# Will this change to a Trainium2 kernel pass its check?

The kernel runs 3 model parts in a row (pe, gru, lumina) on the 8 cores of one Trainium2 chip. It is written with Tile and Bass and kept as a source tree under src/, which a build step joins into one file. The check builds it, runs it in the instruction-level simulator with the race detector on, and compares the outputs with a reference. The source before the change passes.

## The change

~~~diff
--- a/src/lumina/enter.py
+++ b/src/lumina/enter.py
@@ -43,7 +43,7 @@
     return angles.spread(k, [(sb.l_angn[:, i], out[:, :].rearrange("p (c s b) -> p s c b", s=2, b=16)) for i, out in enumerate((sb.l_cosT, sb.l_sinT))])
 def blank_rows(k):
     k.pool.after(k.pool, k.pool.n)
-    k.pool.mark(k.nc.gpsimd.memset(k.sb.l_mix[64:128, 1], 0.0))
+    return k.pool.mark(k.nc.gpsimd.memset(k.sb.l_mix[64:128, 1], 0.0))
 def blank(k):
     nc, sb = k.nc, k.sb
     k.pool.after(k.pe, k.down_done)
--- a/src/lumina/plan.py
+++ b/src/lumina/plan.py
@@ -64,7 +64,7 @@
     ("l_y", V0 + 29696, (P, 12, 32), BF, "l_down", "end"),
     ("l_yn", V0 + 30464, (32, 1536), BF, "l_down", "end"),
 )
-AFTER_TRUNK = ("l_recv", "l_h2all", "l_PT", "l_lnr", "l_rl", "l_m2", "l_send", "l_x2", "l_x2b", "l_c", "l_sq2", "l_rstd", "l_h2", "l_hid", "l_sg", "l_c2", "l_y", "l_yn", "g_yT")
+AFTER_TRUNK = ("l_h2all", "l_x2", "l_x2b", "l_c", "l_sq2", "l_rstd", "l_h2", "l_hid", "l_sg", "l_c2", "l_y", "l_yn", "g_yT")
 def trunk_use(rows):
     return [row[0] for row in rows if row[0] not in AFTER_TRUNK]
 HEADS_USE = ("k_mats", "k_minus", "pe_y0", "g_hT", "g_w_o", "g_b_o", "g_yT", "l_qa", "l_ka", "l_va", "l_m2", "l_PT", "l_lnr", "l_rl", "l_mix", "l_w_o", "l_send", "l_recv")
--- a/src/schedule.py
+++ b/src/schedule.py
@@ -35,7 +35,7 @@
         mlp.output_chunk(k, y, 7, *last_product())
         k.pe.after(k.act, narrow)
         project.seed(k, folded, (1,))
-        enter.blank_rows(k)
+        blanks = enter.blank_rows(k)
         k.x.arrived(k.pool, "nall")
         y0.send(k, 0, 128, sb.pe_y0n[:, 0, 0:896], (k.act, wide))
         y0.send(k, 128, 32, sb.pe_y0n[0:32, 1, 0:896], (k.act, narrow))
@@ -44,8 +44,8 @@
         turns, v = project.run(k, folded, angles.mark, ones, lambda: marks.extend(mlp.last_rows(k, y, banks.of("rows0_last"))))
         y0_last.send(k, 0, 128, sb.pe_y0n[:, 0, 896:1024], (k.act, marks[0]))
         y0_last.send(k, 128, 32, sb.pe_y0n[0:32, 1, 896:1024], (k.act, marks[1]))
-    early = gru.Early(k, g)
-    with passage(k, "heads", plan.HEADS_USE):
+        early = gru.Early(k, g)
+        k.pe.after(k.pool, blanks)
         lumina.weigh_heads(k, turns, v, early)
     def send_early():
         mark = early.rows()
~~~

## Review

The diff drops the passage named "heads" in src/schedule.py, so weigh_heads moves into the trunk's passage, and a new wait k.pe.after(k.pool, blanks) appears. From the hunks in src/schedule.py: what surrounds that passage in src/schedule.py and what follows it?

~~~text
$ cat -n src/schedule.py | sed -n '1,75p'
1	from concourse import mybir
2	from src.common import banks, tables
3	from src.common.results import Rows
4	from src.common.sections import passage
5	from src.common.warm import warm
6	from src.gru import layer as gru
7	from src.gru.output import rows as rows_of
8	from src.lumina import enter, fold, plan, project
9	from src.lumina import layer as lumina
10	from src.lumina import mlp as mlp_of_lumina
11	from src.pe import layer as pe
12	from src.pe import mlp
13	def run(k):
14	    with k.tc.manual_schedule(engines={mybir.EngineType.SP}):
15	        stages(k)
16	def stages(k):
17	    sb = k.sb
18	    y0, y0_last, y1 = Rows(k, "y0", 160, 896), Rows(k, "y0_last", 160, 128), Rows(k, "y1", 96, 768)
19	    y2 = [Rows(k, "y2a", 32, 768), Rows(k, "y2b", 32, 768)]
20	    with passage(k, "trunk", plan.trunk_use(sb.rows), (), (y0, y0_last, y1)):
21	        y, last_product, entry, angles = pe.run(k)
22	        angles.spread(k)
23	        ones, folded, y0_rows = enter.blank(k), fold.Fold(k), mlp.RowsOf(k, y, banks.of("rows0"))
24	        g, late = gru.run(k, entry, lambda: lumina.prefetch_late(k), folded, angles.make)
25	        x, free = enter.norm_and_send(k, g, late, lambda: y0_rows.turn(range(3)))
26	        folded.scale()
27	        folded.weights()
28	        last = rows_of(k, sb.l_xT[:, 0:6], (k.dve, x), banks.of("rows1_late"), sb.g_y1[:, 1], k.act)
29	        y0_rows.turn(range(3, 7))
30	        wide, narrow = y0_rows.copy(slice(0, 896))
31	        for line, mark in free:
32	            k.pe.after(line, mark)
33	        project.seed(k, folded, (0,))
34	        k.pe.after(k.act, last)
35	        mlp.output_chunk(k, y, 7, *last_product())
36	        k.pe.after(k.act, narrow)
37	        project.seed(k, folded, (1,))
38	        enter.blank_rows(k)
39	        k.x.arrived(k.pool, "nall")
40	        y0.send(k, 0, 128, sb.pe_y0n[:, 0, 0:896], (k.act, wide))
41	        y0.send(k, 128, 32, sb.pe_y0n[0:32, 1, 0:896], (k.act, narrow))
42	        y1.send(k, 64, 32, sb.g_y1[0:32, 1], (k.act, last))
43	        marks = []
44	        turns, v = project.run(k, folded, angles.mark, ones, lambda: marks.extend(mlp.last_rows(k, y, banks.of("rows0_last"))))
45	        y0_last.send(k, 0, 128, sb.pe_y0n[:, 0, 896:1024], (k.act, marks[0]))
46	        y0_last.send(k, 128, 32, sb.pe_y0n[0:32, 1, 896:1024], (k.act, marks[1]))
47	    early = gru.Early(k, g)
48	    with passage(k, "heads", plan.HEADS_USE):
49	        lumina.weigh_heads(k, turns, v, early)
50	    def send_early():
51	        mark = early.rows()
52	        warm(k, banks.of("warm_wo2"), 7)
53	        k.x.arrived(k.pool, "att1")
54	        y1.send(k, 0, 64, sb.g_y1[0:64, 0], mark)
55	    with passage(k, "middle", plan.MIDDLE_USE, (y0, y0_last, y1)):
56	        x2 = lumina.middle(k, x, send_early)
57	        for out in (y0, y0_last, y1):
58	            out.arrived(k, k.sp)
59	        k.x.arrived(k.sp, "h2b")
60	        warm(k, banks.of("warm_wo2"), 12)
61	        tables.use(k, tables.SILU)
62	    y0.store(k, k.outs[0], 10, slice(0, 896))
63	    y0_last.store(k, k.outs[0], 10, slice(896, 1024))
64	    y1.store(k, k.outs[1], 6)
65	    with passage(k, "tail", plan.TAIL_USE, y2[:1], y2[1:]):
66	        mlp_of_lumina.run(k, x2, lambda part, rows, ready: y2[part].send(k, 0, 32, rows, ready))
67	        k.x.departed(k.pool, k.x.sent)
68	        y2[0].arrived(k, k.sp)
69	    y2[0].store(k, k.outs[2], 2, slice(0, 768))
70	    with passage(k, "last", (), y2[1:]):
71	        y2[1].arrived(k, k.sp)
72	    y2[1].store(k, k.outs[2], 2, slice(768, 1536), (k.nc.sync, k.nc.scalar))
~~~

Lines 47-49 of src/schedule.py showed early made outside the passages and weigh_heads alone inside "heads"; line 20 gives "trunk" the rows of plan.trunk_use. From the import at line 4 of src/schedule.py: what does a passage do on entry and exit, and so what guard falls away with "heads"?

~~~text
$ cat -n src/common/sections.py | sed -n '1,60p'
1	from contextlib import contextmanager
2	@contextmanager
3	def passage(k, name, uses, rows=(), sends=()):
4	    lines = (k.pe, k.act, k.dve, k.pool) if uses else ()
5	    done = {(r.got, 1): [r.buf[:, :, :]] for r in rows}
6	    if uses:
7	        fin = k.tc.alloc_semaphore(f"fin_{name}")
8	        done[fin, len(lines)] = [*k.sb.whole(uses), *(r.buf[:, :, :] for r in sends)]
9	    with k.tc.tile_critical(name=name, done=done):
10	        yield
11	        for line in lines:
12	            line.after(line, line.n)
13	            line.e.nop().then_inc(fin, 1)
~~~

From the hunk in src/lumina/plan.py, where l_recv, l_PT, l_lnr, l_rl, l_m2 and l_send leave AFTER_TRUNK: at which offsets do these tiles lie, which rows share their bytes, and what lifetimes do the table rows give them?

~~~text
$ cat -n src/lumina/plan.py | sed -n '1,80p'
1	from src.common.names import BF, F32, P
2	from src.pe.plan import A0, W_DN
3	W0 = 68608
4	V0 = 4096
5	L0, L1 = A0, A0 + 29184 + 18048
6	ROWS = (
7	    ("l_w_qkv", W0, (P, 12, 576), BF, "down", "l_qkv"),
8	    ("l_w_o", W0 + 13824, (P, 2, 1536), BF, "down", "l_wo"),
9	    ("l_w_mod", W_DN + 32768, (P, 12, 1152), BF, "att", "wo"),
10	    ("l_w_gate", W0 + 47616, (P, 12, 512), BF, "gru", "l_ff"),
11	    ("l_w_up", W0 + 59904, (P, 12, 512), BF, "gru", "l_ff"),
12	    ("l_w_down", W0 + 72192, (P, 4, 1536), BF, "gru", "l_down"),
13	    ("l_silu", 3264, (P, 12), BF, "start", "wo"),
14	    ("l_modown", 3296, (P, 9), F32, "start", "gru"),
15	    ("l_mod", 3360, (P, 8, 9), F32, "start", "end"),
16	    ("l_g1", 3648, (P, 12), F32, "start", "end"),
17	    ("l_g2", 3712, (P, 12), F32, "start", "end"),
18	    ("l_th", 3776, (P, 12), F32, "start", "gru"),
19	    ("l_c0", 3872, (P, 12), F32, "start", "gru"),
20	    ("l_nT", L0 + 25856, (P, 6, 32), BF, "l_in", "l_in"),
21	    ("l_cx", L0 + 26240, (P, 6, 32), F32, "l_in", "l_in"),
22	    ("l_sqx", L0 + 27008, (P, 6, 32), BF, "l_in", "l_in"),
23	    ("l_rx", L0 + 27392, (P, 2, 32), F32, "l_in", "l_in"),
24	    ("l_nall", L0 + 7680, (P, 8, 6, 32), BF, "up", "l_qkv"),
25	    ("l_sh", 3936, (P, 12), BF, "start", "end"),
26	    ("l_brow", W0 + 22272, (P, 576), BF, "gru", "l_qkv"),
27	    ("l_f0", L0 + 5120, (P, 576), F32, "gru", "l_in"),
28	    ("l_f1", L0 + 10752, (P, 576), F32, "gru", "l_in"),
29	    ("l_f2", L0 + 13056, (P, 576), F32, "gru", "l_in"),
30	    ("l_f3", L0 + 15360, (P, 576), F32, "gru", "l_in"),
31	    ("l_f4", L0 + 52480, (P, 576), F32, "gru", "l_in"),
32	    ("l_f5", W0 + 19968, (P, 576), F32, "gru", "l_in"),
33	    ("l_xT", L1, (P, 12, 32), BF, "l_in", "l_wo"),
34	    ("l_angx", W0 + 84480, (P, 8, 2, 32, 2), BF, "gru", "l_in"),
35	    ("l_angn", L0 + 7424, (P, 2, 2, 32), BF, "up", "l_in"),
36	    ("l_cosT", W0 + 86784, (P, 256), BF, "gru", "l_qkv"),
37	    ("l_sinT", W0 + 87296, (P, 256), BF, "gru", "l_qkv"),
38	    ("l_recv", V0, (P, 8, 384), BF, "l_in", "l_down"),
39	    ("l_h2all", V0 + 6144, (P, 8, 12, 32), BF, "l_in", "l_ff"),
40	    ("l_sq", V0 + 18432, (P, 3, 256), BF, "l_qkv", "l_qkv"),
41	    ("l_rs", V0 + 19968, (P, 3, 256), F32, "l_qkv", "l_qkv"),
42	    ("l_ln", V0 + 23040, (P, 3, 256), F32, "l_qkv", "l_qkv"),
43	    ("l_qg", V0 + 26112, (P, 3, 256), BF, "l_qkv", "l_qkv"),
44	    ("l_t1", V0 + 27648, (P, 3, 256), BF, "l_qkv", "l_qkv"),
45	    ("l_t2", V0 + 29184, (P, 3, 256), BF, "l_qkv", "l_qkv"),
46	    ("l_qa", W_DN + 19456, (P, 3, 256), BF, "gru", "l_att"),
47	    ("l_ka", W_DN + 20992, (P, 3, 256), BF, "gru", "l_att"),
48	    ("l_va", W_DN + 22528, (P, 2, 3, 128), BF, "gru", "l_att"),
49	    ("l_PT", V0 + 35328, (P, 3, 2, 256), BF, "l_att", "l_att"),
50	    ("l_lnr", V0 + 38400, (P, 2, 256), F32, "l_att", "l_att"),
51	    ("l_rl", V0 + 40448, (P, 2, 256), F32, "l_att", "l_att"),
52	    ("l_m2", V0 + 42496, (P, 6), BF, "l_att", "l_att"),
53	    ("l_mix", V0 + 42528, (P, 2, 256), BF, "l_in", "l_wo"),
54	    ("l_send", V0 + 43552, (P, 8, 12, 32), BF, "l_wo", "l_down"),
55	    ("l_x2", V0 + 18432, (P, 12, 32), F32, "l_wo", "l_down"),
56	    ("l_x2b", V0 + 19968, (P, 12, 32), BF, "l_wo", "l_wo"),
57	    ("l_c", V0 + 20736, (P, 12, 32), F32, "l_wo", "l_wo"),
58	    ("l_sq2", V0 + 22272, (P, 12, 32), BF, "l_wo", "l_wo"),
59	    ("l_rstd", V0 + 23040, (P, 2, 32), F32, "l_wo", "l_wo"),
60	    ("l_h2", V0 + 23296, (P, 12, 32), BF, "l_wo", "l_wo"),
61	    ("l_hid", V0 + 24064, (P, 4, 256), BF, "l_ff", "l_down"),
62	    ("l_sg", V0 + 26112, (P, 2, 256), F32, "l_ff", "l_ff"),
63	    ("l_c2", V0 + 28160, (P, 12, 32), F32, "l_down", "l_down"),
64	    ("l_y", V0 + 29696, (P, 12, 32), BF, "l_down", "end"),
65	    ("l_yn", V0 + 30464, (32, 1536), BF, "l_down", "end"),
66	)
67	AFTER_TRUNK = ("l_recv", "l_h2all", "l_PT", "l_lnr", "l_rl", "l_m2", "l_send", "l_x2", "l_x2b", "l_c", "l_sq2", "l_rstd", "l_h2", "l_hid", "l_sg", "l_c2", "l_y", "l_yn", "g_yT")
68	def trunk_use(rows):
69	    return [row[0] for row in rows if row[0] not in AFTER_TRUNK]
70	HEADS_USE = ("k_mats", "k_minus", "pe_y0", "g_hT", "g_w_o", "g_b_o", "g_yT", "l_qa", "l_ka", "l_va", "l_m2", "l_PT", "l_lnr", "l_rl", "l_mix", "l_w_o", "l_send", "l_recv")
71	MIDDLE_USE = ("k_mats", "k_eps", "g_yT", "g_y1", "l_mod", "l_g2", "l_recv", "l_x2", "l_xT", "l_x2b", "l_c", "l_sq2", "l_rstd", "l_h2", "l_h2all")
72	TAIL_USE = (
73	    "k_mats", "l_mod", "l_recv", "l_x2", "l_h2all", "l_w_gate", "l_w_up", "l_w_down", "l_sg", "l_hid", "l_send", "l_c2", "l_y", "l_yn",
74	)
~~~

Sections lines 3-13 showed that a passage whose uses are not empty ends with each of pe, act, dve and pool waiting for itself and adding to fin; plan.py lines 67-70 showed g_yT still left out of the trunk list though HEADS_USE names it. From weigh_heads in src/schedule.py line 49 and the tiles l_PT and l_m2: which engines read and write them, behind which waits?

~~~text
$ cat -n src/lumina/attention.py | sed -n '1,75p'
1	from src.common import banks, softmax
2	from src.common.names import ACT, AXIS, P
3	from src.lumina.config import HEADS, SCALE, TILES, TOKENS
4	BANKS_MAX, BANKS_ROW, BANKS_SCORE, BANKS_OUT = (banks.of(n) for n in ("l_max", "l_row", "l_score", "l_out"))
5	def run(k, turns, v, beside, idle):
6	    nc, sb = k.nc, k.sb
7	    maxima, rows, probs, done = {}, {}, {}, {}
8	    turns[2].hold(k.pe)
9	    k.pe.after(k.act, v)
10	    for h in range(HEADS):
11	        ps = sb.bank(BANKS_MAX[h])
12	        for t in range(TILES):
13	            inst = nc.tensor.matmul(ps[:, t * TOKENS : (t + 1) * TOKENS], lhsT=sb.l_qa[:, h, t * P : (t + 1) * P], rhs=sb.l_ka[:, h], start=True, stop=True)
14	        k.dve.after(k.pe, k.pe.mark(inst))
15	        maxima[h] = k.dve.mark(nc.vector.reduce_max(out=sb.l_m2[:, 2 * h : 2 * h + 2], in_=ps.rearrange("p (t n) -> p t n", t=TILES), axis=AXIS.X))
16	    ring = softmax.Pass(BANKS_ROW)
17	    for h in range(HEADS):
18	        copier = (k.act, k.act, k.dve)[h]
19	        rows[h] = copier, softmax.max_rows(k, sb.l_m2[:, 2 * h : 2 * h + 2], maxima[h], TILES, ring, sb.l_qa[64:65, h], copier)
20	    for h in range(HEADS):
21	        ps = sb.bank(BANKS_SCORE[h])
22	        k.pe.after(*rows[h])
23	        for t in range(TILES):
24	            inst = nc.tensor.matmul(ps[:, t * TOKENS : (t + 1) * TOKENS], lhsT=sb.l_ka[:, h, t * P : (t + 1) * P], rhs=sb.l_qa[:, h], start=True, stop=True)
25	        k.act.after(k.pe, k.pe.mark(inst))
26	        probs[h] = k.act.mark(nc.scalar.activation(out=sb.l_PT[:, h].rearrange("p t n -> p (t n)"), in_=ps, func=ACT.Exp, scale=SCALE))
27	    for h in range(HEADS):
28	        k.pe.after(k.dve, maxima[h])
29	        beside(h)
30	        for t in range(TILES):
31	            done[h] = softmax.value_unit(k, sb.bank(BANKS_OUT[h])[:, 0:TOKENS], sb.l_va[:, t, h], sb.l_PT[:, h, t], probs[h], t == 0, t == TILES - 1)
32	    idle()
33	    mixed = {}
34	    for group in ((0, 1), (2,)):
35	        slot = group[0] // 2
36	        for h in group:
37	            mine, sums = softmax.halves(h == 1)
38	            k.act.after(k.pe, done[h])
39	            inst = softmax.log(k, sb.l_lnr[mine, slot], sb.bank(BANKS_OUT[h])[sums, 0:TOKENS])
40	        k.act.chain(inst)
41	        rows = slice(0, 64 * len(group))
42	        k.dve.after(k.act, k.act.mark(softmax.inverse(k, sb.l_rl[rows, slot], sb.l_lnr[rows, slot])))
43	        for h in group:
44	            mine = softmax.halves(h == 1)[0]
45	            k.dve.after(k.pe, done[h])
46	            mixed[h] = k.dve.mark(nc.vector.tensor_mul(sb.l_mix[mine, h // 2], sb.bank(BANKS_OUT[h])[mine, 0:TOKENS], sb.l_rl[mine, slot]))
47	    return mixed
~~~

Besides the barrier, tiles that join the trunk list may need a placement or a first write. From g_yT, l_mix, l_PT, l_lnr, l_rl, l_m2 and l_send in the plan.py hunk and from Early in src/schedule.py: which lines in src/ name these tiles, Early, weigh_heads and whole?

~~~text
$ grep -rnE 'g_yT|l_mix|l_PT\b|l_lnr|l_rl\b|l_m2|class Early|def weigh_heads|def whole|l_send|fin_' src
src/gru/layer.py:35:class Early:
src/gru/layer.py:45:        self.kept = k.act.mark(k.nc.scalar.copy(k.sb.g_yT[:, :, :], self.part.banks[0]))
src/gru/layer.py:48:        return k.act, output.rows(k, k.sb.g_yT[:, :, :], (k.act, self.kept), banks.of("rows1_early"), k.sb.g_y1[:, 0], k.act)
src/gru/plan.py:24:    ("g_yT", A0 + 17664, (P, 6, 64), BF, "gru", "l_wo"),
src/common/arena.py:28:    def whole(self, names):
src/common/sections.py:7:        fin = k.tc.alloc_semaphore(f"fin_{name}")
src/lumina/reduce.py:7:    dst, src = k.sb.l_send[:, :, m], ps.rearrange("p (s t) -> p s t", t=OWN)
src/lumina/reduce.py:18:            k.x.scatter(f"{key}{i}", dst, k.sb.l_send[:, :, chunks].rearrange("p s m t -> p s (m t)"), (k.pool, behind))
src/lumina/output.py:18:        return nc.tensor.matmul(banks_of(m), lhsT=w, rhs=sb.l_mix[:, chunk], start=chunk == 0, stop=chunk == 1)
src/lumina/layer.py:15:def weigh_heads(k, turns, v, early):
src/lumina/plan.py:49:    ("l_PT", V0 + 35328, (P, 3, 2, 256), BF, "l_att", "l_att"),
src/lumina/plan.py:50:    ("l_lnr", V0 + 38400, (P, 2, 256), F32, "l_att", "l_att"),
src/lumina/plan.py:51:    ("l_rl", V0 + 40448, (P, 2, 256), F32, "l_att", "l_att"),
src/lumina/plan.py:52:    ("l_m2", V0 + 42496, (P, 6), BF, "l_att", "l_att"),
src/lumina/plan.py:53:    ("l_mix", V0 + 42528, (P, 2, 256), BF, "l_in", "l_wo"),
src/lumina/plan.py:54:    ("l_send", V0 + 43552, (P, 8, 12, 32), BF, "l_wo", "l_down"),
src/lumina/plan.py:67:AFTER_TRUNK = ("l_recv", "l_h2all", "l_PT", "l_lnr", "l_rl", "l_m2", "l_send", "l_x2", "l_x2b", "l_c", "l_sq2", "l_rstd", "l_h2", "l_hid", "l_sg", "l_c2", "l_y", "l_yn", "g_yT")
src/lumina/plan.py:70:HEADS_USE = ("k_mats", "k_minus", "pe_y0", "g_hT", "g_w_o", "g_b_o", "g_yT", "l_qa", "l_ka", "l_va", "l_m2", "l_PT", "l_lnr", "l_rl", "l_mix", "l_w_o", "l_send", "l_recv")
src/lumina/plan.py:71:MIDDLE_USE = ("k_mats", "k_eps", "g_yT", "g_y1", "l_mod", "l_g2", "l_recv", "l_x2", "l_xT", "l_x2b", "l_c", "l_sq2", "l_rstd", "l_h2", "l_h2all")
src/lumina/plan.py:73:    "k_mats", "l_mod", "l_recv", "l_x2", "l_h2all", "l_w_gate", "l_w_up", "l_w_down", "l_sg", "l_hid", "l_send", "l_c2", "l_y", "l_yn",
src/lumina/enter.py:46:    k.pool.mark(k.nc.gpsimd.memset(k.sb.l_mix[64:128, 1], 0.0))
src/lumina/attention.py:15:        maxima[h] = k.dve.mark(nc.vector.reduce_max(out=sb.l_m2[:, 2 * h : 2 * h + 2], in_=ps.rearrange("p (t n) -> p t n", t=TILES), axis=AXIS.X))
src/lumina/attention.py:19:        rows[h] = copier, softmax.max_rows(k, sb.l_m2[:, 2 * h : 2 * h + 2], maxima[h], TILES, ring, sb.l_qa[64:65, h], copier)
src/lumina/attention.py:26:        probs[h] = k.act.mark(nc.scalar.activation(out=sb.l_PT[:, h].rearrange("p t n -> p (t n)"), in_=ps, func=ACT.Exp, scale=SCALE))
src/lumina/attention.py:31:            done[h] = softmax.value_unit(k, sb.bank(BANKS_OUT[h])[:, 0:TOKENS], sb.l_va[:, t, h], sb.l_PT[:, h, t], probs[h], t == 0, t == TILES - 1)
src/lumina/attention.py:39:            inst = softmax.log(k, sb.l_lnr[mine, slot], sb.bank(BANKS_OUT[h])[sums, 0:TOKENS])
src/lumina/attention.py:42:        k.dve.after(k.act, k.act.mark(softmax.inverse(k, sb.l_rl[rows, slot], sb.l_lnr[rows, slot])))
src/lumina/attention.py:46:            mixed[h] = k.dve.mark(nc.vector.tensor_mul(sb.l_mix[mine, h // 2], sb.bank(BANKS_OUT[h])[mine, 0:TOKENS], sb.l_rl[mine, slot]))
~~~

The grep gave weigh_heads at src/lumina/layer.py line 15, Early at src/gru/layer.py line 35 and whole at src/common/arena.py line 28, with l_mix written at attention.py line 46 by dve. From layer.py line 15: which calls run beside the heads?

~~~text
$ cat -n src/lumina/layer.py | sed -n '1,60p'
1	from src.lumina import attention, enter, load, output
2	def prefetch_early(k):
3	    for key, out, in_ in load.output_weights(k):
4	        k.stream.push(key, out, in_, [(k.pe, k.up_done[7])])
5	def prefetch_late(k):
6	    for key, pieces in load.mlp_weights(k):
7	        k.stream.pieces(key, pieces, [(k.pe, k.down_done)], 3)
8	class Angles:
9	    def __init__(self, k):
10	        self.batch, self.mark = enter.load_angles(k), None
11	    def spread(self, k):
12	        self.turn = enter.spread_angles(k, self.batch)
13	    def make(self):
14	        self.mark = self.turn()
15	def weigh_heads(k, turns, v, early):
16	    mixed = attention.run(k, turns, v, early.seed, early.make)
17	    early.keep()
18	    output.partials(k, mixed)
19	def middle(k, x, idle):
20	    return output.finish(k, x, idle)
~~~

Open hazards now: g_yT written in a passage whose list leaves it out; banks and bytes V0 + 35328 onward reused with no barrier; l_mix rows 64-128 read before the memset. From tile_critical in sections.py line 9: where in lib/ is done handled, and is an undeclared tile refused?

~~~text
$ grep -rnE 'def tile_critical|def manual_schedule|done: |done=|\bdone\.items|not in done|manual_dep|_critical_done' lib/concourse
(library or docs, not printed)
~~~

The grep pointed to lib/concourse/tile_rust.pyi line 849 for tile_critical; src/lumina/layer.py lines 15-18 showed early.keep and output.partials running inside weigh_heads. From that line 849: what does Tile do at the exit for a tensor such as g_yT which the body writes and done omits?

~~~text
$ cat -n lib/concourse/tile_rust.pyi | sed -n '849,925p'
(library or docs, not printed)
~~~

From output.partials in src/lumina/layer.py line 18 and the grep hit at src/lumina/output.py line 18: which engine reads l_mix and l_w_o, and what wait does it take on the memset of rows 64 to 128?

~~~text
$ cat -n src/lumina/output.py | sed -n '1,60p'
1	from src.common import banks, consts, norm
2	from src.common.names import P
3	from src.common.warm import warm
4	from src.lumina import mod, reduce
5	from src.lumina.config import EPS, GATE_A, KC, OWN, PARTS, SHIFT_M, TOKENS, WIDTH
6	BANKS, BANKS_SUM, BANKS_NORM, BANK_SPARE = (banks.of(n) for n in ("part", "sum", "l_norm", "warm_wo2"))
7	def partials(k, mixed):
8	    nc, sb = k.nc, k.sb
9	    spreads, banks_of = [], lambda m: sb.bank(BANKS[m % 4])[:, 0:TOKENS]
10	    for i in range(2):
11	        k.stream.wait(k.pe, f"l_w_o{i}")
12	    def product(m, chunk):
13	        if m >= 4 and chunk == 0:
14	            k.pe.after(*spreads[m - 4])
15	        for h in ((0, 1), (2,))[chunk]:
16	            k.pe.after(k.dve, mixed[h])
17	        w = sb.l_w_o[:, chunk, m * P : (m + 1) * P]
18	        return nc.tensor.matmul(banks_of(m), lhsT=w, rhs=sb.l_mix[:, chunk], start=chunk == 0, stop=chunk == 1)
19	    for m in range(4):
20	        product(m, 0)
21	    for m in range(KC):
22	        if m >= 4:
23	            product(m, 0)
24	        mark = k.pe.mark(product(m, 1))
25	        spreads.append(reduce.spread(k, m, banks_of(m), mark))
26	        reduce.send(k, "att", spreads, "nall")
27	def finish(k, x_mark, idle):
28	    nc, sb = k.nc, k.sb
29	    idle()
30	    k.dve.after(k.dve, x_mark)
31	    for part, chunks in enumerate(PARTS):
32	        x2 = sb.l_x2[:, chunks]
33	        reduce.gated(k, "att", part, BANKS_SUM[part], GATE_A, x2)
34	        k.dve.mark(nc.vector.tensor_add(sb.l_x2b[:, chunks], x2, sb.l_xT[:, chunks]))
35	        x2_mark = k.dve.mark(nc.vector.tensor_add(x2, x2, sb.l_xT[:, chunks]))
36	    def gather(part, mark):
37	        chunks = PARTS[part]
38	        k.pool.after(k.dve, mark)
39	        k.x.gather(f"h2{'ab'[part]}", sb.l_h2all[:, :, chunks].rearrange("p r c t -> p r (c t)"), sb.l_h2[:, chunks].rearrange("p c t -> p (c t)"), (k.pool, "att1"))
40	    steps = norm.short_norm(
41	        k, x2_mark, sb.l_x2[:, :, :], sb.l_x2b[:, :, :], (k.dve, x2_mark - 1), sb.l_c[:, :, :], sb.l_sq2[:, :, :], sb.l_rstd[:, 1], sb.l_rstd[:, 0], KC, OWN, WIDTH,
42	        consts.eps(k, EPS), BANKS_NORM, sb.l_h2[:, :, :], sb.l_g2[:, :], mod.vector(k, SHIFT_M, 0, KC), PARTS, gather,
43	    )
44	    for count in (4, 8):
45	        next(steps)
46	        warm(k, BANK_SPARE, count)
47	    norm.finish(steps)
48	    return x2_mark
~~~

Output.py lines 10-18 showed pe reading all of l_mix behind k.stream.wait and dve marks, with no wait on pool written in those lines; tile_rust.pyi line 849 did not show the exit. From done in sections.py line 8: what do the docs say of a tensor, here g_yT, which the body uses and done omits?

~~~text
$ grep -rnE 'done=|`done`|tile_critical.*done' docs
(library or docs, not printed)
~~~

The grep pointed to 02-tile.md lines 149-160: a left-out tensor that was placed by hand keeps the drains, with a warning, and the text of its access was cut. Read in docs/trainium-docs/programming-models: is the access to such a left-out tensor, here g_yT, a refusal, and when do waits at entry and exit apply?

~~~text
$ cat -n docs/trainium-docs/programming-models/02-tile.md | sed -n '135,164p'
(library or docs, not printed)
~~~

02-tile.md line 160 answered that leaving out g_yT keeps the drains with a warning, no refusal named. Still open without the barrier: pe overwriting PSUM banks that act or dve still read from project, and l_qa, l_ka, l_va. From turns and banks in attention.py lines 4-9: which banks do both stages use, and what do hold and v cover?

~~~text
$ grep -rnE '\b(l_max|l_row|l_score|l_out|rows0_last|rows1_early)\b|\bturns\b|hold\(|\bsb\.l_va\b|BANKS.* = .*banks\.of|self\.part =|l_t2\[' src
src/pe/output.py:4:BANKS, BANK_B, BANKS_OWN, BANKS_NORM, BANKS_NORM_B = (banks.of(name) for name in ("wo", "wo_b", "own", "norm", "norm_b"))
src/pe/layer.py:39:        k.sp.after(k.pe, projected.turns[2, 0].turned)
src/pe/layer.py:40:        k.sp.after(k.dve, projected.turns[2, 0].raw)
src/pe/layer.py:41:        k.pool.after(k.dve, projected.turns[2, 0].raw)
src/pe/mlp.py:6:BANKS, BANKS_DOWN, BANK_LAST = banks.of("up"), banks.of("down"), banks.of("down_last")
src/pe/project.py:4:BANK_Q, BANK_K, BANKS_TURN, BANK_V, BANK_SPARE = (banks.of(n) for n in ("q", "k", "pair", "v", "spare"))
src/pe/project.py:35:        self.raw, self.angled, self.turns, self.values = {}, {}, {}, {}
src/pe/project.py:59:    cols, before = slice(t0, t0 + n), s.turns.get((i - 1, which))
src/pe/project.py:68:    cols, dst, before = slice(t0, t0 + n), (sb.pe_qa, sb.pe_ka)[which], s.turns.get((i - 1, which))
src/pe/project.py:70:        before.hold(k.pe)
src/pe/project.py:73:    s.turns[i, which] = rope.add(k, s.angled[i, which], bank, n, sb.pe_t1[:, which, 0:n], sb.pe_t2[:, which, 0:n], outs)
src/pe/attention.py:5:BANKS_NARROW, BANKS_WIDE, BANKS_FIRST = banks.of("max")[:1], banks.of("max")[1:2], banks.of("max_first")[::2]
src/pe/attention.py:6:BANKS_SCORE, BANKS_OUT, BANKS_EARLY = banks.of("score"), banks.of("out"), banks.of("tile")
src/pe/attention.py:85:        p.turns[0, which].hold(k.pe)
src/pe/attention.py:91:        p.turns[i, 1].hold(k.pe)
src/gru/layer.py:37:        self.k, self.g, self.part = k, g, output.Output(k, 0, 2, (banks.of("early"),))
src/gru/layer.py:48:        return k.act, output.rows(k, k.sb.g_yT[:, :, :], (k.act, self.kept), banks.of("rows1_early"), k.sb.g_y1[:, 0], k.act)
src/gru/steps.py:5:BANKS_RX, BANKS_Z, BANK_H = banks.of("gate_rx"), banks.of("gate_z"), banks.of("gate_h")
src/schedule.py:44:        turns, v = project.run(k, folded, angles.mark, ones, lambda: marks.extend(mlp.last_rows(k, y, banks.of("rows0_last"))))
src/schedule.py:49:        lumina.weigh_heads(k, turns, v, early)
src/common/banks.py:37:    ("rows0_last", (5,), "l_qkv", "l_qkv", ()),
src/common/banks.py:39:    ("l_score", (0, 1, 2), "l_att", "l_att", ()),
src/common/banks.py:40:    ("l_max", (3, 4, 5), "l_att", "l_att", ()),
src/common/banks.py:41:    ("l_out", (3, 4, 5), "l_att", "l_att", ("l_max",)),
src/common/banks.py:42:    ("l_row", (6, 7), "l_att", "l_att", ()),
src/common/banks.py:43:    ("warm_att", (7,), "l_att", "l_att", ("l_row",)),
src/common/banks.py:44:    ("early", (7,), "l_att", "l_att", ("l_row", "warm_att")),
src/common/banks.py:47:    ("rows1_early", (2,), "l_wo", "l_wo", ("part",)),
src/common/rope.py:32:    def hold(self, line):
src/lumina/output.py:6:BANKS, BANKS_SUM, BANKS_NORM, BANK_SPARE = (banks.of(n) for n in ("part", "sum", "l_norm", "warm_wo2"))
src/lumina/layer.py:15:def weigh_heads(k, turns, v, early):
src/lumina/layer.py:16:    mixed = attention.run(k, turns, v, early.seed, early.make)
src/lumina/mlp.py:6:BANKS_GATE, BANKS_UP, BANKS_DOWN, BANKS_SUM, BANKS_ROWS = (banks.of(n) for n in ("gate", "gated", "part2", "sum2", "rows2"))
src/lumina/project.py:4:BANKS, BANKS_MEAN, BANKS_V = banks.of("pack"), banks.of("mean"), banks.of("l_v")
src/lumina/project.py:46:        inst = nc.scalar.copy(sb.l_va[:, t, head, at : at + 64], ps[:, 64 * head : 64 * head + 64])
src/lumina/project.py:49:    return rope.add(k, mark, BANKS[i], TOKENS, k.sb.l_t1[:, i], k.sb.l_t2[:, i], packs(k)[i][1])
src/lumina/project.py:52:    return rope.products(k, sb.l_qg[:, i], (k.dve, normed), sb.l_cosT[:, :], sb.l_sinT[:, :], sb.l_t1[:, i], sb.l_t2[:, i], None)
src/lumina/project.py:58:    raws, squares, marks, turns = {}, {}, {}, {}
src/lumina/project.py:66:    turns[0] = turn(k, 0, marks[0])
src/lumina/project.py:70:        turns[i] = turn(k, i, marks[i])
(48 lines in all)
~~~

The grep showed rows0_last on bank 5 and l_max on banks 3, 4 and 5 (banks.py lines 37 and 40); it did not show the order of v and the last_rows copies in lumina/project.py, nor the body of hold. The l_mix wait is closed; bank 5 and early byte sharing stay open, and g_yT costs drains. Does the changed kernel pass?

## Verdict

1. The change puts weigh_heads inside "trunk", so the "trunk" exit (sections.py 11-13) and the Tile waits before "heads" no longer stand ahead of attention.
2. l_mix: enter.py 46 clears rows 64-128 of slot 1 on pool; attention.py 46 writes the product for head 2 on dve; output.py 18 reads slot 1 whole on pe. output.py 16 waits for dve marks, not pool. The new k.pe.after(k.pool, blanks) stands ahead of every matmul of weigh_heads on pe, and dve reaches its write through pe marks. Closed.
3. l_qa, l_ka, l_va: attention.py 8-9 waits on turns[2] and v; project.py 46 writes l_va on act. The body of hold was not read: likely covered.
4. PSUM: rows0_last is bank 5 and l_max takes 3, 4, 5 (banks.py 37, 40). The copies carry act marks (schedule.py 45-46) and pe waits for act mark v; whether v follows those copies was not read. Open, and the weightiest risk.
5. g_yT stays in AFTER_TRUNK, yet gru/layer.py 45 writes it in the body. By 02-tile.md line 160 the drains stay, with a warning, when done= omits a tensor written in the context, and what touches such a tensor, if it is written in the body, waits for all work before it: likely neither refusal nor race.
6. l_PT, l_lnr, l_rl, l_m2 and l_send lie from V0 + 35328; no row of lumina/plan.py printed with l_qkv reaches there, but other plans were not read. Open, likely sound.
7. The likely outcome is a pass.

Forecast: passes.

## The check

~~~text
tile_stack_pe_gru_lumina.py: 47 modules, 2190 lines
Relative error of output 0 in the simulator: 2.944e-03
Relative error of output 1 in the simulator: 4.073e-03
Relative error of output 2 in the simulator: 4.556e-03
1 passed
~~~

## What the pass rests on

The run passed, with no race reported on bank 5, l_mix or g_yT. The wait of pe on blanks is the candidate, but pe may reach the memset by another wait. From src/lumina/project.py lines 46-70 in the earlier grep: does run make pe wait on a pool mark that follows the memset, and where does v stand?

~~~text
$ cat -n src/lumina/project.py | sed -n '1,80p'
1	from src.common import banks, consts, norm, rope, vectors
2	from src.common.names import ACT, ALU, P
3	from src.lumina.config import EPS, TOKENS, XC
4	BANKS, BANKS_MEAN, BANKS_V = banks.of("pack"), banks.of("mean"), banks.of("l_v")
5	def packs(k):
6	    sb, low, high = k.sb, slice(0, 64), slice(64, 128)
7	    return (
8	        ("lumina_gq", [(low, sb.l_qa[0:64, 0], k.act), (high, sb.l_qa[0:64, 1], k.dve)]),
9	        ("lumina_gk", [(low, sb.l_ka[0:64, 0], k.act), (high, sb.l_ka[0:64, 1], k.dve)]),
10	        ("lumina_gqk", [(low, sb.l_qa[0:64, 2], k.act), (high, sb.l_ka[0:64, 2], k.dve)]),
11	    )
12	def seed(k, fold, tiles):
13	    for i in range(3) if 0 in tiles else ():
14	        fold.seed(k.sb.bank(BANKS[i])[:, 0:TOKENS], i * P, P, True)
15	    for t in tiles:
16	        fold.seed(k.sb.bank(BANKS_V[t])[:, 0:192], 384, 192, False)
17	def product(k, i, fold):
18	    nc, sb = k.nc, k.sb
19	    ps = sb.bank(BANKS[i])[:, 0:TOKENS]
20	    for c in range(XC):
21	        k.pe.after(k.dve, fold.folded[0, c])
22	        inst = nc.tensor.matmul(ps, lhsT=sb.l_w_qkv[:, c, i * P : (i + 1) * P], rhs=sb.l_nall[:, :, c], start=False, stop=(c == XC - 1), skip_group_check=True)
23	    raw = k.pe.mark(inst)
24	    k.act.after(k.pe, raw)
25	    return raw, k.act.mark(nc.scalar.activation(out=sb.l_sq[:, i], in_=ps, func=ACT.Square))
26	def head_norm(k, i, raw, square, gain):
27	    nc, sb = k.nc, k.sb
28	    ms = sb.bank(BANKS_MEAN[i % 2])[:, 0:TOKENS]
29	    k.pe.after(k.act, square)
30	    mean = k.pe.mark(nc.tensor.matmul(ms, lhsT=sb.k_head[:, :], rhs=sb.l_sq[:, i], start=True, stop=True))
31	    m = norm.root(k, BANKS_MEAN[i % 2], TOKENS, mean, 1, consts.eps(k, EPS), sb.l_ln[:, i], sb.l_rs[:, i])
32	    k.dve.after(k.pe, raw)
33	    k.dve.after(k.act, m)
34	    return k.dve.mark(nc.vector.scalar_tensor_tensor(out=sb.l_qg[:, i], in0=sb.bank(BANKS[i])[:, 0:TOKENS], scalar=vectors.col(k, gain), in1=sb.l_rs[:, i], op0=ALU.mult, op1=ALU.mult))
35	def values(k, fold, t):
36	    nc, sb = k.nc, k.sb
37	    ps = sb.bank(BANKS_V[t])[:, 0:192]
38	    for c in range(XC):
39	        k.pe.after(k.dve, fold.folded[1, c])
40	        for i in range(4):
41	            rows = ps[32 * i : 32 * i + 32]
42	            inst = nc.tensor.matmul(rows, lhsT=sb.l_nall[:, 4 * t + i, c], rhs=sb.l_w_qkv[:, c, 384:576], start=False, stop=(c == XC - 1), skip_group_check=True)
43	    k.act.after(k.pe, k.pe.mark(inst))
44	    for head in range(3):
45	        at = 64 * (head % 2)
46	        inst = nc.scalar.copy(sb.l_va[:, t, head, at : at + 64], ps[:, 64 * head : 64 * head + 64])
47	    return k.act.mark(inst)
48	def turn(k, i, mark):
49	    return rope.add(k, mark, BANKS[i], TOKENS, k.sb.l_t1[:, i], k.sb.l_t2[:, i], packs(k)[i][1])
50	def angled(k, i, normed):
51	    sb = k.sb
52	    return rope.products(k, sb.l_qg[:, i], (k.dve, normed), sb.l_cosT[:, :], sb.l_sinT[:, :], sb.l_t1[:, i], sb.l_t2[:, i], None)
53	def run(k, fold, tables, ones, beside):
54	    gains = [gain for gain, _ in packs(k)]
55	    k.dve.after(k.act, tables)
56	    k.act.after(k.pool, ones)
57	    k.x.arrived(k.pe, "nall")
58	    raws, squares, marks, turns = {}, {}, {}, {}
59	    for i in range(2):
60	        raws[i], squares[i] = product(k, i, fold)
61	    marks[0] = angled(k, 0, head_norm(k, 0, raws[0], squares[0], gains[0]))
62	    raws[2], squares[2] = product(k, 2, fold)
63	    marks[1] = angled(k, 1, head_norm(k, 1, raws[1], squares[1], gains[1]))
64	    values(k, fold, 0)
65	    marks[2] = angled(k, 2, head_norm(k, 2, raws[2], squares[2], gains[2]))
66	    turns[0] = turn(k, 0, marks[0])
67	    v = values(k, fold, 1)
68	    beside()
69	    for i in (1, 2):
70	        turns[i] = turn(k, i, marks[i])
71	    return turns, v
~~~

From the memset at src/lumina/enter.py line 46 and the hunk around it: what stands ahead of blank_rows on pool in enter.py, and do other lines there give a pool mark to pe, act or dve after it, so that attention would be ordered behind the memset without the new wait?

~~~text
$ cat -n src/lumina/enter.py | sed -n '1,65p'
1	from src.common import banks, consts, norm, rope
2	from src.common.lines import Batch
3	from src.common.names import ACT, ALU, P
4	from src.lumina import load
5	from src.lumina.config import EPS, GRU_WIDTH, OWN, XC
6	BANK_ANGLES, BANKS_NORM = banks.of("angles"), banks.of("norm_x")
7	def norm_and_send(k, g, late, idle):
8	    nc, sb = k.nc, k.sb
9	    parts, n = [], OWN
10	    for i in range(2):
11	        chunks = slice(3 * i, 3 * i + 3)
12	        k.dve.after(k.pe, late.add(g, i))
13	        x = k.dve.mark(nc.vector.tensor_copy(sb.l_xT[:, chunks], late.banks[i]))
14	        parts += [(sb.l_xT[:, c], k.dve, x) for c in range(3 * i, 3 * i + 3)]
15	    row = lambda ap: ap.unsqueeze(1).broadcast_to([P, XC, n])
16	    k.dve.after(k.pe, norm.sums(k, parts, BANKS_NORM[0], n))
17	    k.dve.after(k.dve, x)
18	    idle()
19	    mean = row(sb.bank(BANKS_NORM[0])[:, 0:n])
20	    centred = k.dve.mark(nc.vector.scalar_tensor_tensor(out=sb.l_cx[:, :, :], in0=mean, scalar=-1.0 / GRU_WIDTH, in1=sb.l_xT[:, 0:XC], op0=ALU.mult, op1=ALU.add))
21	    k.act.after(k.dve, centred)
22	    squared = k.act.mark(nc.scalar.activation(out=sb.l_sqx[:, :, :], in_=sb.l_cx[:, :, :], func=ACT.Square))
23	    total = norm.sums(k, [(sb.l_sqx[:, c], k.act, squared) for c in range(XC)], BANKS_NORM[1], n)
24	    root = norm.root(k, BANKS_NORM[1], n, total, GRU_WIDTH, consts.eps(k, EPS), sb.l_rx[:, 1], sb.l_rx[:, 0])
25	    k.dve.after(k.act, root)
26	    k.dve.after(k.dve, centred)
27	    normed = k.dve.mark(nc.vector.tensor_mul(sb.l_nT[:, :, :], sb.l_cx[:, :, :], row(sb.l_rx[:, 0])))
28	    k.pool.after(k.dve, normed)
29	    k.pool.after(k.pool, k.pool.n)
30	    k.pool.after(k.dve, x)
31	    k.pool.mark(nc.gpsimd.tensor_copy(sb.l_xT[:, XC:], sb.l_xT[:, 0:XC]))
32	    k.x.gather("nall", sb.l_nall[:, :, :, :].rearrange("p r c t -> p r (c t)"), sb.l_nT[:, :, :].rearrange("p c t -> p (c t)"), (k.pool, "mod"))
33	    return x, ((k.act, root), (k.dve, normed))
34	def load_angles(k):
35	    batch = Batch(k.tc, "l_angles")
36	    load.angles(k, batch)
37	    return batch
38	def spread_angles(k, batch):
39	    sb = k.sb
40	    batch.done(k.pool)
41	    k.pool.after(k.pe, k.down_done)
42	    angles = rope.Tables(sb.l_angx, BANK_ANGLES)
43	    return angles.spread(k, [(sb.l_angn[:, i], out[:, :].rearrange("p (c s b) -> p s c b", s=2, b=16)) for i, out in enumerate((sb.l_cosT, sb.l_sinT))])
44	def blank_rows(k):
45	    k.pool.after(k.pool, k.pool.n)
46	    return k.pool.mark(k.nc.gpsimd.memset(k.sb.l_mix[64:128, 1], 0.0))
47	def blank(k):
48	    nc, sb = k.nc, k.sb
49	    k.pool.after(k.pe, k.down_done)
50	    k.pool.after(k.pool, k.pool.n)
51	    nc.gpsimd.memset(sb.l_qa[64:128, :, :], 0.0)
52	    k.pool.chain(nc.gpsimd.memset(sb.l_ka[64:128, :, :], 1.0))
53	    k.pool.chain(nc.gpsimd.memset(sb.l_va[:, :, :, :], 1.0))
54	    return k.pool.mark(nc.gpsimd.memset(sb.l_w_o[64:128, 1], 0.0))
~~~

The diff adds one wait of pe on pool. A wait on a pool mark between the memset and output.py line 18, by pe or by an engine that pe then waits on, could stand in for it. From k.pe.after(k.pool, blanks) in the diff: which lines in src/ wait on k.pool, and which mark pool instructions?

~~~text
$ grep -rnE 'after\(k\.pool|k\.pool\.mark|, k\.pool\)|\(k\.pool,|k\.x\.arrived' src
src/pe/first.py:10:    k.pool.after(k.pool, k.pool.n)
src/pe/first.py:137:        k.pe.after(k.pool, k.cols)
src/pe/norm.py:21:    s.roots[t] = k.pool.mark(consts.inverse_root(k, rs, 1))
src/pe/norm.py:24:    k.dve.after(k.pool, s.roots[t])
src/pe/output.py:21:            k.dve.after(k.pool, k.cols)
src/pe/output.py:28:        k.x.arrived(k.pe, f"mix{j}")
src/pe/output.py:47:    k.x.arrived(k.pe, "mix2")
src/pe/layer.py:35:    silu = mod.condition(k, (k.pool, k.cols))
src/pe/layer.py:42:        k.sp.after(k.pool, k.pool.mark(nc.gpsimd.memset(sb.pe_xo[:, 1], 0.0)))
src/pe/layer.py:58:    k.x.arrived(k.sp, "mix2")
src/pe/attention.py:86:    k.pe.after(k.pool, p.blank)
src/gru/state.py:28:    k.act.after(k.pool, blank)
src/gru/state.py:29:    k.dve.after(k.pool, blank)
src/schedule.py:39:        k.x.arrived(k.pool, "nall")
src/schedule.py:48:        k.pe.after(k.pool, blanks)
src/schedule.py:53:        k.x.arrived(k.pool, "att1")
src/schedule.py:59:        k.x.arrived(k.sp, "h2b")
src/schedule.py:67:        k.x.departed(k.pool, k.x.sent)
src/common/sections.py:4:    lines = (k.pe, k.act, k.dve, k.pool) if uses else ()
src/common/results.py:15:            k.x.arrived(line, key)
src/common/rope.py:12:            spread = k.pool.mark(nc.gpsimd.tensor_copy(self.wide[:, 4 * i : 4 * i + n, h], src))
src/common/rope.py:16:        k.pe.after(k.pool, spread)
src/lumina/reduce.py:18:            k.x.scatter(f"{key}{i}", dst, k.sb.l_send[:, :, chunks].rearrange("p s m t -> p s (m t)"), (k.pool, behind))
src/lumina/reduce.py:22:    k.x.arrived(k.pe, f"{key}{part}")
src/lumina/output.py:39:        k.x.gather(f"h2{'ab'[part]}", sb.l_h2all[:, :, chunks].rearrange("p r c t -> p r (c t)"), sb.l_h2[:, chunks].rearrange("p c t -> p (c t)"), (k.pool, "att1"))
src/lumina/mlp.py:16:            k.x.arrived(k.pe, "h2a" if c < PARTS[0].stop else "h2b")
src/lumina/project.py:56:    k.act.after(k.pool, ones)
src/lumina/project.py:57:    k.x.arrived(k.pe, "nall")
src/lumina/mod.py:16:    return k.pool.mark(nc.gpsimd.tensor_scalar_mul(sb.l_silu[:, :], sb.l_c0[:, :], 0.5))
src/lumina/mod.py:19:    k.pe.after(k.pool, silu)
src/lumina/mod.py:38:    k.x.arrived(k.dve, "mod")
src/lumina/enter.py:29:    k.pool.after(k.pool, k.pool.n)
src/lumina/enter.py:31:    k.pool.mark(nc.gpsimd.tensor_copy(sb.l_xT[:, XC:], sb.l_xT[:, 0:XC]))
src/lumina/enter.py:32:    k.x.gather("nall", sb.l_nall[:, :, :, :].rearrange("p r c t -> p r (c t)"), sb.l_nT[:, :, :].rearrange("p c t -> p (c t)"), (k.pool, "mod"))
src/lumina/enter.py:45:    k.pool.after(k.pool, k.pool.n)
src/lumina/enter.py:46:    return k.pool.mark(k.nc.gpsimd.memset(k.sb.l_mix[64:128, 1], 0.0))
src/lumina/enter.py:50:    k.pool.after(k.pool, k.pool.n)
src/lumina/enter.py:54:    return k.pool.mark(nc.gpsimd.memset(sb.l_w_o[64:128, 1], 0.0))
~~~

project.py lines 67-68 showed beside running after v, so v does not cover the last_rows copies; the act parts of turn 2 come later, so turns[2].hold likely does. The grep of pool waits showed no pe wait on a pool mark from the memset to output.py line 18 other than schedule.py 48. Does the race detector report l_mix without it?

The wait of pe on blanks at src/schedule.py line 48 orders the pool memset of l_mix rows 64-128 in slot 1 (enter.py 46) before the pe matmuls of output.py 18 that read the whole slot. Pool waits in the printed list reach pe otherwise from earlier marks such as ones, through act in project.py 56. Without this line the dve marks for head 2 cover rows 0-64 alone, and the read by pe should be an unordered read after write, reported by the race detector.

~~~diff
--- a/src/schedule.py
+++ b/src/schedule.py
@@ -45,7 +45,6 @@
         y0_last.send(k, 0, 128, sb.pe_y0n[:, 0, 896:1024], (k.act, marks[0]))
         y0_last.send(k, 128, 32, sb.pe_y0n[0:32, 1, 896:1024], (k.act, marks[1]))
         early = gru.Early(k, g)
-        k.pe.after(k.pool, blanks)
         lumina.weigh_heads(k, turns, v, early)
     def send_early():
         mark = early.rows()
~~~

The build likely succeeds and the run likely ends in a data race: RaceCondition on l_mix between the gpsimd memset of rows 64-128 and a pe matmul of output.py line 18.

~~~text
tile_stack_pe_gru_lumina.py: 47 modules, 2189 lines
E   concourse.bass_interp.WorkerRaceCondition: Worker process crashed during simulation: 1 (exit code 1), 2 (exit code 1), 3 (exit code 1), 4 (exit code 1), 5 (exit code 1), 6 (exit code 1), 7 (exit code 1), 8 (exit code 1)
E   Worker 1 raised bass_rust.RaceCondition: Single-core race (core 0)
E   READ(timed_kernel/l_mix_223) without proper synchronization with prior op WRITE(timed_kernel/l_mix_223) which is Pool instruction #85, but this READ is only synchronized with Pool instructions through #83.
E   Prior Instruction I-3758 :  PL Memset wait:S[line_pool]>=57 out=[dt.bfloat16@timed_kernel/l_mix_223_set+33024:[[512, 64], [1, 256]]] mode=Const constant=0  update:S[line_pool]++1 layer=timed_kernel
E   Current Instruction I-4055 :  PE Matmult wait:S[line_dve]>=213 out=[dt.float32@psum_banks_set:[[4096, 128], [1, 256]]] in=[dt.bfloat16@timed_kernel/l_mix_223_set+256:[[512, 128], [1, 256]], dt.bfloat16@timed_kernel/l_w_o_178_set+1536:[[3072, 128], [1, 128]]] start_tensor_calc=False stop_tensor_calc=True tile_size=(128, 128) tile_position=(0, 0)  update:S[line_pe]++1 layer=timed_kernel
E   Prior WRITE AP: PhysicalAccessPattern(ap=[[512, 64], [1, 256]], offset=33024, dtype=dt.bfloat16, dynamic_ap_info=None, memref='timed_kernel/l_mix_223', memsetref='timed_kernel/l_mix_223_set', shape_register=None, bass_ap=None)
E   Current READ AP: PhysicalAccessPattern(ap=[[512, 128], [1, 256]], offset=256, dtype=dt.bfloat16, dynamic_ap_info=None, memref='timed_kernel/l_mix_223', memsetref='timed_kernel/l_mix_223_set', shape_register=None, bass_ap=None)
E   Shadow view of prior WRITE:2053
E   Shadow view of current READ:2319
E   Prior Instruction Traceback:
E     File "test_sim_stack_pe_gru_lumina.py", line 1161, in test_tile_stack_pe_gru_lumina
E       _rtest()
E     File "test_sim_stack_pe_gru_lumina.py", line 867, in test_tile_stack_pe_gru_lumina
E       _ret = tile_stack_pe_gru_lumina_kernel(tc, ins, outs)
E     File "src/main.py:36, in tile_stack_pe_gru_lumina_kernel
E       schedule__run(k)
E     File "src/schedule.py:15, in schedule__run
E       schedule__stages(k)
E     File "src/schedule.py:38, in schedule__stages
E       blanks = lumina_enter__blank_rows(k)
E     File "src/lumina/enter.py:46, in lumina_enter__blank_rows
E       return k.pool.mark(k.nc.gpsimd.memset(k.sb.l_mix[64:128, 1], 0.0))
E   Current Instruction Traceback:
E     File "test_sim_stack_pe_gru_lumina.py", line 1161, in test_tile_stack_pe_gru_lumina
E       _rtest()
E     File "test_sim_stack_pe_gru_lumina.py", line 867, in test_tile_stack_pe_gru_lumina
E       _ret = tile_stack_pe_gru_lumina_kernel(tc, ins, outs)
E     File "src/main.py:36, in tile_stack_pe_gru_lumina_kernel
E       schedule__run(k)
E     File "src/schedule.py:15, in schedule__run
E       schedule__stages(k)
E     File "src/schedule.py:48, in schedule__stages
E       lumina_layer__weigh_heads(k, turns, v, early)
E     File "src/lumina/layer.py:18, in lumina_layer__weigh_heads
E       lumina_output__partials(k, mixed)
E     File "src/lumina/output.py:24, in lumina_output__partials
E       mark = k.pe.mark(product(m, 1))
E     File "src/lumina/output.py:18, in product
E       return nc.tensor.matmul(banks_of(m), lhsT=w, rhs=sb.l_mix[:, chunk], start=chunk == 0, stop=chunk == 1)
E   caused by RuntimeError: in instruction I-4055: OpDebugInfo(OpDebugInfoData { op_name: None, tensorizer_id: None, filename: Some("tile_stack_pe_gru_lumina.py"), lineno: Some(1265), bass_funcname: Some("lumina_output__partials.<locals>.product"), kernel_name: Some("test_tile_stack_pe_gru_lumina:timed_kernel"), 
E   (The other workers' errors are in this exception's `raised`, and on stderr.)
1 failed
~~~

## Why

With "heads" gone, the pool memset of l_mix rows 64-128 in slot 1 (enter.py line 46) and the pe matmuls that read the whole slot (output.py line 18) stand in one passage. Output.py line 16 waits for dve marks; the new k.pe.after(k.pool, blanks) adds the order behind pool. The check passed with that wait; taking its line alone away ended in RaceCondition on l_mix: the read was synchronized with Pool only through #83, while the memset is #85. The runs do not isolate what orders PSUM bank 5, shared by rows0_last and l_max, or what leaving g_yT out of the trunk list does. Here the read of l_mix slot 1 held with a passage edge or a pe wait between it and the pool memset, and failed with neither.

Read before the verdict: src/schedule.py:1-75, src/common/sections.py:1-60, src/lumina/plan.py:1-80, src/lumina/attention.py:1-75, src/lumina/layer.py:1-60, lib/concourse/tile_rust.pyi:849-925, src/lumina/output.py:1-60, docs/trainium-docs/programming-models/02-tile.md:135-164.
